# Will this change to a Trainium2 kernel pass its check?

The kernel runs 3 model parts in a row (electra, cnx2, lstm) on the 8 cores of one Trainium2 chip. It is written with Tile and Bass and kept as a source tree under src/, which a build step joins into one file. The check builds it, runs it in the instruction-level simulator with the race detector on, and compares the outputs with a reference. The source before the change passes.

## The change

~~~diff
--- a/src/cnx2/layer.py
+++ b/src/cnx2/layer.py
@@ -2,7 +2,7 @@
 from src.common.exchange import Mail
 from src.common.pe import spin
 def run(env, s, loads):
-    h_mail, y_mail = ([Mail(env, f"c_{n}{h}", renew=h == 0) for h in range(2)] for n in "hy")
+    h_mail, y_mail = ([Mail(env, f"c_{n}{h}", renew=h == 1) for h in range(2)] for n in "hy")
     z_mail = Mail(env, "c_z", renew=True)
     def load(mail):
         env.stream.issue(s, loads.pop(0), gate=(mail.sent, mail.sent.n))
@@ -16,7 +16,7 @@
         prepare.fold_up(env, s, b)
         if b == 0:
             prepare.diagonals(env, s, 1, 2, 5)
-        load(h_mail[0])
+        load(h_mail[1])
         spin(env, s, (1, 0), 3)
         s.need(env.nc.tensor, f"c_wup{b}")
         spin(env, s, (1, 0), 2)
@@ -30,10 +30,8 @@
             prepare.diagonals(env, s, 1, 5, 7)
         response.scale(env, s)
         ffn.down(env, s, b, y_mail)
-        load(y_mail[0])
-        spin(env, s, (3, 1), 2)
-        y_mail[0].sent.hold(env.nc.tensor, y_mail[0].sent.n)
-        spin(env, s, (3, 1), 2)
+        load(y_mail[1])
+        spin(env, s, (3, 1), 3)
         finish.add(env, s, b == 1)
     for h in range(2):
         s.need(env.nc.gpsimd, f"c_y1{h}")
--- a/src/common/views.py
+++ b/src/common/views.py
@@ -5,8 +5,6 @@
     return bass.AP(ap.tensor, ap.offset + start * step, [part, [stride * step, count], [step, width]])
 def spread(ap, count):
     return bass.AP(ap.tensor, ap.offset, [*map(list, ap.ap), [0, count]])
-def same(ap, count):
-    return bass.AP(ap.tensor, ap.offset, [list(ap.ap[0]), [0, count]])
 def repeat(ap, count):
     dims = [list(d) for d in ap.ap]
     return bass.AP(ap.tensor, ap.offset, [dims[0], [0, count], *dims[1:]])
--- a/src/lstm/layer.py
+++ b/src/lstm/layer.py
@@ -9,35 +9,37 @@
 from src.lstm.recur import Recurrence
 Act = mybir.ActivationFunctionType
 PLAN = {
-    4: ["0.project"], 5: ["0.flip", "0.share_x"], 6: ["0.scale", "0.up"], 7: ["0.turn", "0.down0"], 8: ["0.down12", "0.share_parts", "1.project"],
-    9: ["1.flip", "1.share_x", "0.total"], 10: ["0.share_out", "1.scale", "1.up"], 11: ["1.turn", "1.down0", "2.project"],
+    4: ["0.project"], 5: ["0.flip", "0.share_x"], 6: ["0.scale"], 7: ["0.up"], 8: ["0.turn", "0.down0", "1.project"],
+    9: ["1.flip", "1.share_x", "0.down12"], 10: ["0.share_parts", "1.scale", "1.up"], 11: ["2.project", "1.turn"],
 }
-TAIL = ["3.project", "2.flip", "2.share_x", "3.flip", "3.share_x", "1.down12", "1.share_parts", "sqrt", "2.scale", "2.up", "3.scale", "3.up",
+TAIL = ["2.flip", "2.share_x", "3.project", "3.flip", "3.share_x", "0.total", "1.down", "0.share_out", "1.share_parts", "sqrt", "2.scale", "2.up",
+        "3.scale", "3.up",
         "2.turn", "3.turn", "2.down", "2.share_parts", "3.down", "3.share_parts", "1.total", "1.share_out", "2.total", "2.share_out",
         "3.total", "3.share_out"]
 RESIDUAL = {1: 0, 2: 1, 7: 2, 9: 3}
-STORES = {4: "l_y1r", 6: "e_y0all", 11: "l_out0"}
-SPINS = {0: 2, 1: 2, 2: 2, 5: 2, 7: 1, 9: 1}
+STORES = {7: "l_y1r", 8: "e_y0all"}
+SPINS = {0: 2, 1: 2, 2: 2, 3: 1}
 def run(env, s, loads):
-    mails = {n: Mail(env, f"l_{n}") for n in ("x0", "x1", "p0", "p1", "p3", "o0", "o1", "o2", "o3")}
-    posts = [Post(env, s, g, steps, mails[f"x{g % 2}"], mails[("p0", "p1", "p0", "p3")[g]], mails[f"o{g}"], g == 3) for g, steps in enumerate(TILES)]
+    mails = {n: Mail(env, f"l_{n}") for n in ("x0", "x1", "p0", "p1", "p2", "p3", "o0", "o1", "o2", "o3")}
+    posts = [Post(env, s, g, steps, mails[f"x{g % 2}"], mails[f"p{g}"], mails[f"o{g}"], g == 3) for g, steps in enumerate(TILES)]
     rec, y0 = Recurrence(env, s), leave.Share(env)
     tables.warm(env, s, Act.Sigmoid)
     rows.gather(env, s)
     for i in range(STEPS):
         step(env, s, rec, posts, i, y0)
         if loads:
-            env.stream.issue(s, loads.pop(0), gate=(s.dve, rec.copied))
+            env.stream.issue(s, loads.pop(0), gate=(rec.mails[i % 2].sent, rec.mails[i % 2].sent.n))
         if i in STORES:
             s.done(s.dve, rec.copied, STORES[i])
     assert not loads
     rec.close()
-    rec.mails[(STEPS - 1) % 2].arrived.hold(env.nc.tensor, rec.arrived[STEPS])
     for name in TAIL:
         if name == "sqrt":
             tables.warm(env, s, Act.Sqrt)
-        else:
-            stage(posts, name)
+            continue
+        if name == "3.project":
+            rec.mails[(STEPS - 1) % 2].arrived.hold(env.nc.tensor, rec.arrived[STEPS])
+        stage(posts, name)
     return posts
 def stage(posts, name):
     g, what = name.split(".")
@@ -59,8 +61,6 @@
         for e in (nc.vector, nc.gpsimd):
             rec.mails[(i - 1) % 2].arrived.hold(e, rec.arrived[i])
         next(p for p in posts if i - 1 in p.steps).keep(i - 1)
-    if i == 6:
-        prepare.mlp_gain(env, s, range(9, 12))
     rec.cell(i)
     if i + 1 < STEPS:
         rec.bias(i + 1)
@@ -73,14 +73,14 @@
     if i == 3:
         prepare.mlp_columns(env, s)
         prepare.mlp_bias(env, s)
-        prepare.mlp_mean(env, s, range(0, 6))
-    if i == 4:
-        prepare.mlp_mean(env, s, range(6, 12))
     for name in PLAN.get(i, []):
         stage(posts, name)
     if i in (4, 5):
-        prepare.mlp_gain(env, s, range(3) if i == 4 else range(3, 9))
-    spin(env, s, (3, 1), SPINS.get(i, 0))
+        prepare.mlp_gain(env, s, range(5) if i == 4 else range(5, 12))
+    if i == 6:
+        prepare.mlp_sums(env, s, range(12), (2, 0))
+    if i in SPINS:
+        spin(env, s, (1, (i + 1) % 2), SPINS[i])
     if i < 3:
         rows.turn(env, s, i)
     if i in RESIDUAL:
--- a/src/lstm/plan.py
+++ b/src/lstm/plan.py
@@ -12,7 +12,7 @@
     ("l_h", (128, V), BF16), ("l_hs", (V, 2, 128), BF16),
 ]
 POST_ROWS = [
-    ("l_staged", (27, 128), BF16), ("l_y1r", (128, 3, 768), BF16), ("l_tr", (128, SLOTS, ROWS), BF16), ("l_X", (128, 2, SLOTS, ROWS), BF16), ("l_z", (128, 2, MID), BF16), ("l_mean", (128, MID), F32),
+    ("l_staged", (27, 128), BF16), ("l_y1r", (128, 3, 768), BF16), ("l_tr", (128, SLOTS, ROWS), BF16), ("l_X", (128, 2, SLOTS, ROWS), BF16), ("l_z", (128, 2, MID), BF16), ("l_sums", (128, MID), F32), ("l_zf", (128, MID), F32),
     ("l_hid", (128, 2, 3, ROWS), BF16), ("l_xT", (UNITS // 2, 2, 2, ROWS), BF16), ("l_xs", (128, 2, UNITS), BF16),
 ]
 POST = [
--- a/src/lstm/post.py
+++ b/src/lstm/post.py
@@ -5,7 +5,7 @@
 from src.lstm.config import BATCH, EPS, MID, SLOTS, UNITS, weight_slot
 Act = mybir.ActivationFunctionType
 HALF = UNITS // 2
-RINGS = {"project": (2, 0), "flip": (2, 1), "up": (3, 0), "turn": (2, 1), "down": ((3, 1), (2, 0), (2, 1)), "total": (3, 0)}
+RINGS = {"project": (3, 1), "flip": (2, 1), "up": (3, 0), "turn": (2, 1), "down": ((3, 0), (2, 0), (2, 1)), "total": (3, 1)}
 LAST = {"project": (0, 0), "flip": (0, 1), "up": (1, 0), "turn": (1, 1), "down": ((0, 0), (0, 1), (1, 0)), "total": (1, 1)}
 class Post:
     def __init__(self, env, s, g, steps, x_mail, p_mail, o_mail, last):
@@ -56,42 +56,49 @@
         self.note("kept_read", (s.pe, m))
         s.pe.hold(nc.vector, m)
         self.need(nc.vector, "xres")
-        x = s.dve(nc.vector.tensor_tensor(out=xo, in0=ps, in1=a["l_xres"][0:r, self.ring, :], op=Op.add))
-        s.give(self.banks["project"], s.dve, x)
-        self.note("xo_made", (s.dve, x))
-        s.dve.hold(nc.scalar, x)
-        s.dve.hold(nc.vector, x)
+        self.before("flipped", nc.vector, 2)
         self.before("x_sent", nc.vector, 2)
-        self.before("flipped", nc.scalar, 2)
-        c = s.act(nc.scalar.activation(a["l_xs"][0:r, self.ring, :], xo, Act.Copy))
-        self.note("xs", (s.act, c))
+        x = [s.dve(nc.vector.tensor_tensor(out=out, in0=ps, in1=a["l_xres"][0:r, self.ring, :], op=Op.add)) for out in (a["l_xs"][0:r, self.ring, :], xo)]
+        s.give(self.banks["project"], s.dve, x[1])
+        self.note("xs", (s.dve, x[0]))
+        self.note("xo_made", (s.dve, x[1]))
+        s.dve.hold(nc.vector, x[1])
         st = s.dve(nc.vector.bn_stats(out=a["l_st"][0:r, self.ring, :], in_=xo))
-        self.note("st", (s.dve, st), (s.act, c))
+        self.note("st", (s.dve, st))
         s.done(s.pe, m, "l_hT", "l_tr", "l_wo")
-        s.done(s.act, c, "l_xs", "l_xo")
-        s.done(s.dve, st, "l_xres", "l_xo", "l_st")
+        s.done(s.dve, st, "l_xres", "l_xo", "l_st", "l_xs")
     def flip(self):
-        a, nc, s, r = self.a, self.nc, self.s, self.r
-        ps, xs = s.take(self.banks["flip"]), a["l_xs"][0:r, self.ring, :]
+        a, nc, s, r, n = self.a, self.nc, self.s, self.r, 2 if self.r > BATCH else 4
+        ps, xs, w = s.take(self.banks["flip"]), a["l_xs"][0:r, self.ring, :], UNITS // n
         self.need(nc.tensor, "xs")
-        for h in range(2):
-            mm = transpose(self.env, ps[0:HALF, r * h:r * h + r], xs[:, HALF * h:HALF * h + HALF], a["ident"][0:r, 0:r])
+        for h in range(n):
+            mm = transpose(self.env, ps[0:w, r * h:r * h + r], xs[:, w * h:w * h + w], a["ident"][0:r, 0:r])
         m = s.pe(mm)
         self.note("flipped", (s.pe, m))
-        s.pe.hold(nc.vector, m)
-        self.before("x_sent", nc.vector, 2)
-        c = s.dve(nc.vector.tensor_copy(out=a["l_xT"][:, self.ring, :, 0:r], in_=ps[0:HALF, 0:2 * r].rearrange("p (h r) -> p h r", h=2)))
-        s.give(self.banks["flip"], s.dve, c)
-        self.note("xT", (s.dve, c))
+        s.pe.hold(nc.scalar, m)
+        self.before("x_sent", nc.scalar, 2)
+        out = a["l_xT"][0:w, self.ring, :, :].rearrange("p h r -> p (h r)")[:, 0:n * r]
+        c = s.act(nc.scalar.activation(out, ps[0:w, 0:n * r], Act.Copy))
+        s.give(self.banks["flip"], s.act, c)
+        self.note("xT", (s.act, c))
         s.done(s.pe, m, "l_xs", "ident")
-        s.done(s.dve, c, "l_xT")
+        s.done(s.act, c, "l_xT")
+    def X(self):
+        x = self.a["l_X"][:, self.ring, :, :].rearrange("p s r -> p (s r)")
+        if self.r == BATCH:
+            return x[:, 0:SLOTS * BATCH].rearrange("p (k f) -> p k f", k=3)
+        return x[:, 0:SLOTS * self.r].rearrange("p (s r) -> p s r", s=SLOTS)
     def share_x(self):
         a, env, nc, mail, r, i = self.a, self.env, self.nc, self.x_mail, self.r, self.ring
         self.need(nc.gpsimd, "st")
         self.need(nc.gpsimd, "xT")
         mail.send(env, a["l_stall"][0:r, i, :, :], a["l_st"][0:r, i, :], "repeat", "R p f -> S p R f")
-        for h in range(2):
-            m = mail.send(env, a["l_X"][:, i, 6 * h:6 * h + 6, 0:r], a["l_xT"][:, i, h, 0:r], "repeat", "R (k q) f -> S (q R) k f", k=6, q=16)
+        x, xT = self.X(), a["l_xT"][:, i, :, :].rearrange("p h r -> p (h r)")
+        if r == BATCH:
+            m = mail.send(env, x, xT[0:UNITS // 4, 0:4 * r], "repeat", "R (k q) f -> S (q R) k f", k=3, q=16)
+        else:
+            for h in range(2):
+                m = mail.send(env, x[:, 6 * h:6 * h + 6, :], xT[:, r * h:r * h + r], "repeat", "R (k q) f -> S (q R) k f", k=6, q=16)
         self.note("x", (mail.arrived, m))
         self.note("x_sent", (mail.sent, mail.sent.n))
         env.stream.hold(nc.gpsimd, "l_bmd")
@@ -113,17 +120,23 @@
         ps = s.take(self.banks["up"])[0:r, 0:MID]
         self.need(nc.tensor, "x")
         s.need(nc.tensor, "l_wmup")
+        x = self.X()
         for k in range(SLOTS):
-            mm = nc.tensor.matmul(ps, lhsT=a["l_X"][:, i, k, 0:r], rhs=a["l_wmup"][:, k, :], start=k == 0, stop=k == SLOTS - 1)
+            lhs, w = (x[:, k // 4, BATCH * (k % 4):BATCH * (k % 4) + BATCH], weight_slot(k)) if r == BATCH else (x[:, k, :], k)
+            mm = nc.tensor.matmul(ps, lhsT=lhs, rhs=a["l_wmup"][:, w, :], start=k == 0, stop=k == SLOTS - 1)
         m = s.pe(mm)
         s.pe.hold(nc.vector, m)
         self.need(nc.vector, "scale")
+        s.need(nc.vector, "l_sums")
         self.before("turned", nc.vector, 2)
-        z = s.dve(nc.vector.tensor_scalar_mul(a["l_z"][0:r, i, :], ps, a["l_mv"][0:r, i, 2:3]))
-        s.give(self.banks["up"], s.dve, z)
+        z, mv = a["l_zf"][0:r, :], a["l_mv"][0:r, i, :]
+        m2 = s.dve(nc.vector.scalar_tensor_tensor(out=z, in0=a["l_sums"][0:r, :], scalar=mv[:, 0:1], in1=ps, op0=Op.mult, op1=Op.add))
+        s.give(self.banks["up"], s.dve, m2)
+        s.dve.hold(nc.vector, m2)
+        z = s.dve(nc.vector.tensor_scalar_mul(a["l_z"][0:r, i, :], z, mv[:, 2:3]))
         self.note("z", (s.dve, z))
         s.done(s.pe, m, "l_X", "l_wmup")
-        s.done(s.dve, z, "l_z", "l_mv")
+        s.done(s.dve, z, "l_z", "l_zf", "l_mv", "l_sums")
     def turn(self):
         a, nc, s, r, i = self.a, self.nc, self.s, self.r, self.ring
         ps = s.take(self.banks["turn"])[:, 0:3 * r].rearrange("p (m r) -> p m r", m=3)
@@ -137,13 +150,12 @@
         self.before("hid_read", nc.scalar, 2)
         for m in range(3):
             h = s.act(nc.scalar.activation(a["l_hid"][:, i, m, 0:r], ps[:, m, :], Act.Relu, bias=a["l_bmup"][:, m:m + 1]))
+            self.note(f"hid{m}_", (s.act, h))
         s.give(self.banks["turn"], s.act, h)
-        self.note("hid", (s.act, h))
         s.done(s.pe, mark, "l_z", "ident")
         s.done(s.act, h, "l_hid", "l_bmup")
     def down(self, ns=range(3)):
         a, nc, s, r, i = self.a, self.nc, self.s, self.r, self.ring
-        self.need(nc.tensor, "hid")
         self.env.stream.hold(nc.tensor, "l_wmdown")
         for e in (nc.scalar, nc.vector):
             self.before("p_sent", e, 2)
@@ -151,6 +163,7 @@
             bank = self.banks["down"][n]
             ps = s.take(bank)[0:r, :]
             for m in range(3):
+                self.need(nc.tensor, f"hid{m}_")
                 mm = nc.tensor.matmul(ps, lhsT=a["l_hid"][:, i, m, 0:r], rhs=a["l_wmdown"][:, m, 512 * n:512 * n + 512], start=m == 0, stop=m == 2)
             m = s.pe(mm)
             out = a["l_psend"][0:r, i, 512 * n:512 * n + 512]
--- a/src/lstm/prepare.py
+++ b/src/lstm/prepare.py
@@ -1,8 +1,9 @@
+from concourse import mybir
 from concourse.alu_op_type import AluOpType as Op
 from src.common import columns, fold
 from src.common.arena import BF16
-from src.common.views import same
-from src.lstm.config import BATCH, H, MID, SLOTS, V, weight_slot
+from src.lstm.config import BATCH, MID, SLOTS, V, weight_slot
+Act = mybir.ActivationFunctionType
 def initial(env, s, bank):
     nc, a = env.nc, env.arena
     env.stream.hold(nc.gpsimd, "l_h0")
@@ -37,23 +38,27 @@
     env.stream.hold(nc.tensor, "l_wmup")
     s.need(nc.tensor, "l_colb")
     m = fold.bias(env, s, a["l_wmup"], SLOTS, 3, colb[:, 12:24], col[:, 24:27], a["l_bmup"][:], (3, 1))
-    s.note("l_bmup", (s.dve, m))
-def mlp_mean(env, s, ks):
-    nc, a, colb = env.nc, env.arena, env.arena["l_colb"]
-    ps = (s.take((3, 0)) if ks[0] == 0 else a.banks[3][:, 0, :])[:, 0:MID]
+    s.note("l_bmup", (s.dve, m), (s.pe, s.pe.n))
+    s.done(s.pe, s.pe.n, "l_colb")
+def mlp_gain(env, s, ks):
+    a = env.arena
+    s.need(env.nc.scalar, "l_bmup", "l_colb")
     for k in ks:
-        mm = nc.tensor.matmul(ps, lhsT=same(colb[:, k:k + 1], 128), rhs=a["l_wmup"][:, k, :], start=k == 0, stop=k == SLOTS - 1)
+        w = a["l_wmup"][:, k, :]
+        m = s.act(env.nc.scalar.activation(w, w, Act.Copy, scale=a["l_col"][:, k:k + 1]))
+    s.note("l_wmup", (s.act, m))
+    s.done(s.act, m, "l_wmup", "l_col")
+def mlp_sums(env, s, ks, bank):
+    nc, a = env.nc, env.arena
+    ps = (s.take(bank) if ks[0] == 0 else a.banks[bank[0]][:, bank[1], :])[:, 0:MID]
+    s.need(nc.tensor, "l_wmup")
+    for k in ks:
+        mm = nc.tensor.matmul(ps, lhsT=a["ones"][:], rhs=a["l_wmup"][:, k, :], start=k == 0, stop=k == SLOTS - 1)
     if ks[-1] == SLOTS - 1:
         s.pe.hold(nc.vector, s.pe(mm))
-        m = s.dve(nc.vector.tensor_scalar(out=a["l_mean"][:], in0=ps, scalar1=1.0 / H, scalar2=None, op0=Op.mult))
-        s.give((3, 0), s.dve, m)
-        s.dve.hold(nc.vector, m)
-        s.done(s.pe, s.pe.n, "l_colb")
-def mlp_gain(env, s, ks):
-    a, nc = env.arena, env.nc
-    for k in ks:
-        w = a["l_wmup"][:, k, :]
-        m = s.dve(nc.vector.scalar_tensor_tensor(out=w, in0=w, scalar=a["l_col"][:, k:k + 1], in1=a["l_mean"][:], op0=Op.mult, op1=Op.subtract))
-    s.note("l_wmup", (s.dve, m))
-    s.done(s.dve, m, "l_wmup", "l_col", "l_mean")
+        m = s.dve(nc.vector.tensor_scalar(out=a["l_sums"][:], in0=ps, scalar1=-1.0, scalar2=None, op0=Op.mult))
+        s.give(bank, s.dve, m)
+        s.note("l_sums", (s.dve, m))
+        s.done(s.pe, s.pe.n, "ones", "l_wmup")
+        s.done(s.dve, m, "l_sums")
 
--- a/src/lstm/recur.py
+++ b/src/lstm/recur.py
@@ -7,7 +7,7 @@
 G = 4 * V
 class Recurrence:
     def __init__(self, env, s):
-        self.env, self.s, self.mails = env, s, [Mail(env, f"l_h{i}") for i in range(2)]
+        self.env, self.s, self.mails = env, s, [Mail(env, f"l_h{i}", renew=True) for i in range(2)]
         self.arrived, self.updated = {}, {}
     def bank(self, i):
         return self.env.arena.banks[0][:, i % 2, 0:G]
--- a/src/schedule.py
+++ b/src/schedule.py
@@ -31,8 +31,8 @@
                     lambda i: ((lloads.state(env), cloads.small(env, 1)), (thin("pool", 18, 32),))[i])
         w_in, mlp = lloads.w_in(env), lloads.mlp(env)
         wo, up, md = mlp[0:8], mlp[8:16], mlp[16:19]
-        pauses = [w0[1:] + w1[0:1], w1[1:] + w_in[0:2], w_in[2:6], w_in[6:8] + wo[0:4], wo[4:8] + up[0:4], up[4:8] + lloads.mlp_small(env),
-                  md[0:1], md[1:2], md[2:3]]
+        pauses = [w0[1:] + wo[0:3], w1[0:1] + w_in[0:2], w1[1:] + w_in[2:4], w_in[4:6] + wo[3:5], w_in[6:8] + wo[5:8], [],
+                  lloads.mlp_small(env) + up[0:3], up[3:6], up[6:8], md[0:1], md[1:2], md[2:3]]
         cnx2.run(env, s, pauses)
         posts = lstm.run(env, s, pauses)
         banks = [b[:] for b in env.arena.banks]
~~~

## Review

What do Mail, its renew flag and its sent counter do?

~~~text
$ cat -n src/common/exchange.py | sed -n '1,28p'
1	from src.common.lines import Line
2	ARRIVED = 16
3	class Mail:
4	    def __init__(self, env, name, renew=False):
5	        self.name, self.renew, self.outs = name, renew, []
6	        self.arrived = Line(env.tc, f"{name}_in", ARRIVED, fresh=True)
7	        env.transfers.append(self.arrived)
8	        self.own(env)
9	    def own(self, env):
10	        self.sent = Line(env.tc, f"{self.name}_out{len(self.outs) or ''}", env.nc.gpsimd.remote_dma_broadcast_local_sem_inc)
11	        self.outs.append(self.sent)
12	        env.transfers.append(self.sent)
13	    def send(self, env, dst, src, kind, pattern, **sizes):
14	        if self.renew and self.sent.n:
15	            self.own(env)
16	        env.nc.gpsimd.remote_dma_broadcast_einops(dst, src, self.arrived.sem, self.sent.sem, sizes=sizes or None, **{kind: pattern})
17	        self.arrived.n += ARRIVED
18	        self.sent.n += self.sent.step
19	        return self.arrived.n
20	    def close(self, s, dst, src):
21	        s.done(self.arrived, self.arrived.n, *dst)
22	        for sent in self.outs:
23	            s.done(sent, sent.n, *src)
24	def hello(env, s):
25	    a, mail = env.arena, Mail(env, "hello")
26	    s.need(env.nc.gpsimd, "half")
27	    mail.send(env, a["hello"][:].rearrange("p (r f) -> p r f", f=1), a["half"][0:1, 0:1], "repeat", "R p f -> S p R f")
28	    mail.close(s, ["hello"], ["half"])
~~~

How do the marks, need, done, note, give and take of the shared lines object work, and which waits do they emit?

~~~text
$ cat -n src/common/lines.py | sed -n '1,45p'
1	from contextlib import contextmanager
2	class Line:
3	    def __init__(self, tc, name, step=1, fresh=False):
4	        self.sem, self.step, self.n, self.name = tc.alloc_semaphore(name, fresh=fresh), step, 0, name
5	    def __call__(self, inst):
6	        inst.then_inc(self.sem, self.step)
7	        self.n += self.step
8	        return self.n
9	    def hold(self, engine, mark):
10	        engine.wait_ge(self.sem, mark)
11	class Section:
12	    def __init__(self, env, done):
13	        self.env, self.done_at, self.board, self.credit = env, done, {}, {}
14	        self.pe, self.act, self.dve, self.pool = env.lines
15	    def done(self, line, mark, *names):
16	        whole = [self.env.arena[n][:] if isinstance(n, str) else self.env.arena.pair_of(n) for n in names]
17	        self.done_at.setdefault((line.sem, mark), []).extend(whole)
18	    def close_lines(self):
19	        for line in (*self.env.lines, *self.env.transfers):
20	            if line.n:
21	                self.done_at.setdefault((line.sem, line.n), [])
22	    def note(self, name, *marks):
23	        self.board[name] = marks
24	    def need(self, engine, *names):
25	        for name in names:
26	            for line, mark in self.board[name]:
27	                line.hold(engine, mark)
28	    def meet(self, *engines):
29	        for engine in engines:
30	            for line in self.env.lines:
31	                line.hold(engine, line.n)
32	    def give(self, bank, line, mark):
33	        self.credit[bank] = (line, mark)
34	    def take(self, bank):
35	        if bank in self.credit:
36	            line, mark = self.credit.pop(bank)
37	            line.hold(self.env.nc.tensor, mark)
38	        return self.env.arena.banks[bank[0]][:, bank[1], :]
39	@contextmanager
40	def section(env, name):
41	    done = {}
42	    with env.tc.tile_critical(name=name, done=done):
43	        sec = Section(env, done)
44	        yield sec
45	        sec.close_lines()
~~~

In what order do the steps, the post stages and the loads stand?

~~~text
$ cat -n src/lstm/layer.py | sed -n '1,80p'
1	from concourse import mybir
2	from src.common import tables
3	from src.common.exchange import Mail
4	from src.common.pe import spin
5	from src.electra import leave
6	from src.lstm import prepare, rows
7	from src.lstm.config import SLOTS, STEPS, TILES
8	from src.lstm.post import Post
9	from src.lstm.recur import Recurrence
10	Act = mybir.ActivationFunctionType
11	PLAN = {
12	    4: ["0.project"], 5: ["0.flip", "0.share_x"], 6: ["0.scale", "0.up"], 7: ["0.turn", "0.down0"], 8: ["0.down12", "0.share_parts", "1.project"],
13	    9: ["1.flip", "1.share_x", "0.total"], 10: ["0.share_out", "1.scale", "1.up"], 11: ["1.turn", "1.down0", "2.project"],
14	}
15	TAIL = ["3.project", "2.flip", "2.share_x", "3.flip", "3.share_x", "1.down12", "1.share_parts", "sqrt", "2.scale", "2.up", "3.scale", "3.up",
16	        "2.turn", "3.turn", "2.down", "2.share_parts", "3.down", "3.share_parts", "1.total", "1.share_out", "2.total", "2.share_out",
17	        "3.total", "3.share_out"]
18	RESIDUAL = {1: 0, 2: 1, 7: 2, 9: 3}
19	STORES = {4: "l_y1r", 6: "e_y0all", 11: "l_out0"}
20	SPINS = {0: 2, 1: 2, 2: 2, 5: 2, 7: 1, 9: 1}
21	def run(env, s, loads):
22	    mails = {n: Mail(env, f"l_{n}") for n in ("x0", "x1", "p0", "p1", "p3", "o0", "o1", "o2", "o3")}
23	    posts = [Post(env, s, g, steps, mails[f"x{g % 2}"], mails[("p0", "p1", "p0", "p3")[g]], mails[f"o{g}"], g == 3) for g, steps in enumerate(TILES)]
24	    rec, y0 = Recurrence(env, s), leave.Share(env)
25	    tables.warm(env, s, Act.Sigmoid)
26	    rows.gather(env, s)
27	    for i in range(STEPS):
28	        step(env, s, rec, posts, i, y0)
29	        if loads:
30	            env.stream.issue(s, loads.pop(0), gate=(s.dve, rec.copied))
31	        if i in STORES:
32	            s.done(s.dve, rec.copied, STORES[i])
33	    assert not loads
34	    rec.close()
35	    rec.mails[(STEPS - 1) % 2].arrived.hold(env.nc.tensor, rec.arrived[STEPS])
36	    for name in TAIL:
37	        if name == "sqrt":
38	            tables.warm(env, s, Act.Sqrt)
39	        else:
40	            stage(posts, name)
41	    return posts
42	def stage(posts, name):
43	    g, what = name.split(".")
44	    getattr(posts[int(g)], what)()
45	def step(env, s, rec, posts, i, y0):
46	    nc = env.nc
47	    if i == 0:
48	        env.stream.hold(nc.tensor, "l_bin", "l_win", "l_wback")
49	        s.need(nc.tensor, "part", "l_start")
50	        rec.bias(0)
51	        rec.gates_h(0, stop=False)
52	        s.need(nc.tensor, "y1t_first0")
53	        rec.gates_x(0, (0, 1, 2, 6, 7, 8))
54	        s.need(nc.tensor, "y1t_first1")
55	        rec.ready = s.pe(rec.gates_x(0, (3, 4, 5, 9, 10, 11), stop=True))
56	        s.need(nc.tensor, "y1t")
57	    else:
58	        rec.gates_h(i)
59	        for e in (nc.vector, nc.gpsimd):
60	            rec.mails[(i - 1) % 2].arrived.hold(e, rec.arrived[i])
61	        next(p for p in posts if i - 1 in p.steps).keep(i - 1)
62	    if i == 6:
63	        prepare.mlp_gain(env, s, range(9, 12))
64	    rec.cell(i)
65	    if i + 1 < STEPS:
66	        rec.bias(i + 1)
67	        rec.gates_x(i + 1, range(0, 8))
68	    rec.share(i)
69	    if i < 4:
70	        y0.quarter(s, i)
71	    if i + 1 < STEPS:
72	        rec.gates_x(i + 1, range(8, SLOTS))
73	    if i == 3:
74	        prepare.mlp_columns(env, s)
75	        prepare.mlp_bias(env, s)
76	        prepare.mlp_mean(env, s, range(0, 6))
77	    if i == 4:
78	        prepare.mlp_mean(env, s, range(6, 12))
79	    for name in PLAN.get(i, []):
80	        stage(posts, name)
~~~

In src/lstm/layer.py line 30, loads are gated on the DVE mark rec.copied, and Mail allocates a new sent line at each renewed send (exchange.py lines 14-15). How do share_x, scale, up, turn and down in the post file wait and mark?

~~~text
$ cat -n src/lstm/post.py | sed -n '81,160p'
81	        s.pe.hold(nc.vector, m)
82	        self.before("x_sent", nc.vector, 2)
83	        c = s.dve(nc.vector.tensor_copy(out=a["l_xT"][:, self.ring, :, 0:r], in_=ps[0:HALF, 0:2 * r].rearrange("p (h r) -> p h r", h=2)))
84	        s.give(self.banks["flip"], s.dve, c)
85	        self.note("xT", (s.dve, c))
86	        s.done(s.pe, m, "l_xs", "ident")
87	        s.done(s.dve, c, "l_xT")
88	    def share_x(self):
89	        a, env, nc, mail, r, i = self.a, self.env, self.nc, self.x_mail, self.r, self.ring
90	        self.need(nc.gpsimd, "st")
91	        self.need(nc.gpsimd, "xT")
92	        mail.send(env, a["l_stall"][0:r, i, :, :], a["l_st"][0:r, i, :], "repeat", "R p f -> S p R f")
93	        for h in range(2):
94	            m = mail.send(env, a["l_X"][:, i, 6 * h:6 * h + 6, 0:r], a["l_xT"][:, i, h, 0:r], "repeat", "R (k q) f -> S (q R) k f", k=6, q=16)
95	        self.note("x", (mail.arrived, m))
96	        self.note("x_sent", (mail.sent, mail.sent.n))
97	        env.stream.hold(nc.gpsimd, "l_bmd")
98	        xo = a["l_xo"][0:r, self.g, :]
99	        self.note("xo", (self.s.pool, self.s.pool(nc.gpsimd.tensor_tensor(out=xo, in0=xo, in1=a["l_bmd"][0:r, :], op=Op.add))))
100	        mail.close(self.s, ["l_X", "l_stall"], ["l_xT", "l_st"])
101	        self.s.done(self.s.pool, self.s.pool.n, "l_xo", "l_bmd")
102	    def scale(self):
103	        a, nc, s, r, i = self.a, self.nc, self.s, self.r, self.ring
104	        self.need(nc.vector, "x")
105	        root = "act" if self.last or self.g == 2 else "pool"
106	        m = norm.row_scale(self.env, s, a["l_stall"][0:r, i, :, :].rearrange("p r f -> p (r f)"), 8, a["l_mv"][0:r, i, :], EPS, root=root)
107	        self.note("scale", (s.dve if root == "act" else s.pool, m))
108	        s.done(s.dve, s.dve.n, "l_stall", "l_mv")
109	        s.done(s.pool, s.pool.n, "l_mv", "half")
110	        s.done(s.act, s.act.n, "l_mv")
111	    def up(self):
112	        a, nc, s, r, i = self.a, self.nc, self.s, self.r, self.ring
113	        ps = s.take(self.banks["up"])[0:r, 0:MID]
114	        self.need(nc.tensor, "x")
115	        s.need(nc.tensor, "l_wmup")
116	        for k in range(SLOTS):
117	            mm = nc.tensor.matmul(ps, lhsT=a["l_X"][:, i, k, 0:r], rhs=a["l_wmup"][:, k, :], start=k == 0, stop=k == SLOTS - 1)
118	        m = s.pe(mm)
119	        s.pe.hold(nc.vector, m)
120	        self.need(nc.vector, "scale")
121	        self.before("turned", nc.vector, 2)
122	        z = s.dve(nc.vector.tensor_scalar_mul(a["l_z"][0:r, i, :], ps, a["l_mv"][0:r, i, 2:3]))
123	        s.give(self.banks["up"], s.dve, z)
124	        self.note("z", (s.dve, z))
125	        s.done(s.pe, m, "l_X", "l_wmup")
126	        s.done(s.dve, z, "l_z", "l_mv")
127	    def turn(self):
128	        a, nc, s, r, i = self.a, self.nc, self.s, self.r, self.ring
129	        ps = s.take(self.banks["turn"])[:, 0:3 * r].rearrange("p (m r) -> p m r", m=3)
130	        self.need(nc.tensor, "z")
131	        for m in range(3):
132	            mm = transpose(self.env, ps[:, m, :], a["l_z"][0:r, i, 128 * m:128 * m + 128], a["ident"][0:r, 0:r])
133	        mark = s.pe(mm)
134	        self.note("turned", (s.pe, mark))
135	        s.pe.hold(nc.scalar, mark)
136	        s.need(nc.scalar, "l_bmup")
137	        self.before("hid_read", nc.scalar, 2)
138	        for m in range(3):
139	            h = s.act(nc.scalar.activation(a["l_hid"][:, i, m, 0:r], ps[:, m, :], Act.Relu, bias=a["l_bmup"][:, m:m + 1]))
140	        s.give(self.banks["turn"], s.act, h)
141	        self.note("hid", (s.act, h))
142	        s.done(s.pe, mark, "l_z", "ident")
143	        s.done(s.act, h, "l_hid", "l_bmup")
144	    def down(self, ns=range(3)):
145	        a, nc, s, r, i = self.a, self.nc, self.s, self.r, self.ring
146	        self.need(nc.tensor, "hid")
147	        self.env.stream.hold(nc.tensor, "l_wmdown")
148	        for e in (nc.scalar, nc.vector):
149	            self.before("p_sent", e, 2)
150	        for n in ns:
151	            bank = self.banks["down"][n]
152	            ps = s.take(bank)[0:r, :]
153	            for m in range(3):
154	                mm = nc.tensor.matmul(ps, lhsT=a["l_hid"][:, i, m, 0:r], rhs=a["l_wmdown"][:, m, 512 * n:512 * n + 512], start=m == 0, stop=m == 2)
155	            m = s.pe(mm)
156	            out = a["l_psend"][0:r, i, 512 * n:512 * n + 512]
157	            if n == 1:
158	                s.pe.hold(nc.scalar, m)
159	                mark = (s.act, s.act(nc.scalar.activation(out, ps, Act.Copy)))
160	            else:
~~~

In what order do cell, share, bias and gates_x use the banks and the mails, and what is rec.copied?

~~~text
$ cat -n src/lstm/recur.py | sed -n '1,69p'
1	from concourse import mybir
2	from concourse.alu_op_type import AluOpType as Op
3	from src.common.arena import BF16
4	from src.common.exchange import Mail
5	from src.lstm.config import BATCH, CT, SLOTS, V, XK, weight_slot
6	Act = mybir.ActivationFunctionType
7	G = 4 * V
8	class Recurrence:
9	    def __init__(self, env, s):
10	        self.env, self.s, self.mails = env, s, [Mail(env, f"l_h{i}") for i in range(2)]
11	        self.arrived, self.updated = {}, {}
12	    def bank(self, i):
13	        return self.env.arena.banks[0][:, i % 2, 0:G]
14	    def gates(self, i, lhs, w, slots, start=False, stop=False):
15	        ps = self.bank(i)
16	        for c in slots:
17	            for j in range(CT):
18	                mm = self.env.nc.tensor.matmul(ps[BATCH * j:BATCH * j + BATCH, :].rearrange("p (g v) -> p g v", g=4), lhsT=lhs(c),
19	                                               rhs=w(c)[:, :, V * j:V * j + V], start=start and c == 0, stop=stop and c == slots[-1])
20	        return mm
21	    def bias(self, i):
22	        a = self.env.arena
23	        self.s.take((0, i % 2))
24	        return self.gates(i, lambda c: a["part"][:], lambda c: a["l_bin"][:], [0], start=True)
25	    def gates_x(self, i, slots, stop=False):
26	        a = self.env.arena
27	        return self.gates(i, lambda c: a["y1t"][:, c % XK, BATCH * i:BATCH * i + BATCH], lambda c: a["l_win"][:, c, :, :], slots, stop=stop)
28	    def gates_h(self, i, stop=True):
29	        a, nc = self.env.arena, self.env.nc
30	        if i in self.arrived:
31	            self.mails[(i - 1) % 2].arrived.hold(nc.tensor, self.arrived[i])
32	        mm = self.gates(i, lambda c: a["l_hT"][:, i, BATCH * c:BATCH * c + BATCH], lambda c: a["l_wback"][:, weight_slot(c), :, :], range(SLOTS), stop=stop)
33	        self.ready = self.s.pe(mm) if stop else None
34	    def cell(self, i):
35	        s, nc, a = self.s, self.env.nc, self.env.arena
36	        ps, gc, m2 = self.bank(i), a["l_gc"], a["l_m"]
37	        iff, o = a["l_if"][:, i % 2, :], a["l_o"][:, i % 2, :]
38	        s.pe.hold(nc.scalar, self.ready)
39	        s.act(nc.scalar.activation(gc[:, 0:V], ps[:, 2 * V:3 * V], Act.Tanh))
40	        m = s.act(nc.scalar.activation(iff, ps[:, 0:2 * V], Act.Sigmoid))
41	        s.act.hold(nc.vector, m)
42	        p = s.dve(nc.vector.tensor_tensor(out=m2[:], in0=iff, in1=gc[:], op=Op.mult))
43	        s.give((0, i % 2), s.act, s.act(nc.scalar.activation(o, ps[:, 3 * V:4 * V], Act.Sigmoid)))
44	        s.dve.hold(nc.vector, p)
45	        u = s.dve(nc.vector.tensor_tensor(out=gc[:, V:2 * V], in0=m2[:, 0:V], in1=m2[:, V:2 * V], op=Op.add))
46	        s.dve.hold(nc.scalar, u)
47	        t = s.act(nc.scalar.activation(a["l_tc"][:], gc[:, V:2 * V], Act.Tanh))
48	        s.act.hold(nc.vector, t)
49	        self.updated[i] = s.dve(nc.vector.tensor_tensor(out=a["l_h"][:], in0=o, in1=a["l_tc"][:], op=Op.mult))
50	    def share(self, i):
51	        env, s, nc, a = self.env, self.s, self.env.nc, self.env.arena
52	        pt, hs, mail = s.take((1, i % 2)).bitcast(BF16)[0:V, 0:128], a["l_hs"][:, i % 2, :], self.mails[i % 2]
53	        s.dve.hold(nc.tensor, self.updated[i])
54	        m = s.pe(nc.tensor.transpose(pt, a["l_h"][:], a["ident"][:]))
55	        s.pe.hold(nc.vector, m)
56	        mail.sent.hold(nc.vector, mail.sent.n)
57	        m = s.dve(nc.vector.tensor_copy(out=hs, in_=pt))
58	        s.give((1, i % 2), s.dve, m)
59	        s.dve.hold(nc.gpsimd, m)
60	        self.copied = m
61	        dst = a["l_hT"][:, i + 1, :].rearrange("p (k f) -> p k f", k=3)
62	        self.arrived[i + 1] = mail.send(env, dst, hs, "repeat", "R (k q) f -> S (q R) k f", k=3, q=16)
63	    def close(self):
64	        s = self.s
65	        s.done(s.pe, s.pe.n, "l_hT", "l_wback", "l_win", "y1t", "l_bin", "part", "l_h")
66	        s.done(s.act, s.act.n, "l_if", "l_o", "l_gc", "l_tc")
67	        s.done(s.dve, s.dve.n, "l_if", "l_o", "l_gc", "l_m", "l_tc", "l_h", "l_hs")
68	        for mail in self.mails:
69	            mail.close(s, ["l_hT"], ["l_hs"])
~~~

Which engine reads l_colb, l_col and l_wmup before the change?

~~~text
$ cat -n src/lstm/prepare.py | sed -n '1,58p'
1	from concourse.alu_op_type import AluOpType as Op
2	from src.common import columns, fold
3	from src.common.arena import BF16
4	from src.common.views import same
5	from src.lstm.config import BATCH, H, MID, SLOTS, V, weight_slot
6	def initial(env, s, bank):
7	    nc, a = env.nc, env.arena
8	    env.stream.hold(nc.gpsimd, "l_h0")
9	    h0 = a["l_h0p"][:].rearrange("b (s c) -> b s c", s=SLOTS)
10	    m = s.pool(nc.gpsimd.tensor_copy(out=h0.rearrange("b s (q r) -> b s q r", r=8), in_=a["l_h0"][:].rearrange("b (r s q) -> b s q r", r=8, q=16)))
11	    s.done(s.pool, m, "l_h0", "l_h0p")
12	    ps = s.take(bank).bitcast(BF16)
13	    s.pool.hold(nc.tensor, m)
14	    for c in range(SLOTS):
15	        mm = nc.tensor.transpose(ps[:, BATCH * c:BATCH * c + BATCH], h0[:, weight_slot(c), :], a["ident"][0:BATCH, 0:BATCH])
16	    m = s.pe(mm)
17	    s.pe.hold(nc.vector, m)
18	    m2 = s.dve(nc.vector.tensor_copy(out=a["l_hT"][:, 0, :], in_=ps[:, 0:SLOTS * BATCH]))
19	    s.give(bank, s.dve, m2)
20	    env.stream.hold(nc.vector, "l_c0")
21	    last = s.dve(nc.vector.tensor_copy(out=a["l_gc"][:, V:2 * V], in_=a["l_c0"][:]))
22	    s.note("l_start", (s.dve, last))
23	    s.done(s.pe, m, "l_h0p")
24	    s.done(s.dve, last, "l_c0")
25	def mlp_columns(env, s):
26	    nc, a = env.nc, env.arena
27	    env.stream.hold(nc.vector, "l_stage")
28	    out, src = a["l_staged"], a["l_stage"]
29	    s.dve(nc.vector.tensor_copy(out=out[:], in_=src[:]))
30	    s.dve.hold(nc.vector, s.dve.n)
31	    m = s.dve(nc.vector.tensor_copy(out=out[0:2 * SLOTS, :].rearrange("n (q r) -> n q r", r=8), in_=src[0:2 * SLOTS, :].rearrange("n (r q) -> n q r", r=8)))
32	    s.dve.hold(nc.tensor, m)
33	    s.done(s.dve, m, "l_stage")
34	    columns.turn(env, s, "l_staged", 27, (3, 1), "l_col", "l_colb")
35	def mlp_bias(env, s):
36	    nc, a, col, colb = env.nc, env.arena, env.arena["l_col"], env.arena["l_colb"]
37	    env.stream.hold(nc.tensor, "l_wmup")
38	    s.need(nc.tensor, "l_colb")
39	    m = fold.bias(env, s, a["l_wmup"], SLOTS, 3, colb[:, 12:24], col[:, 24:27], a["l_bmup"][:], (3, 1))
40	    s.note("l_bmup", (s.dve, m))
41	def mlp_mean(env, s, ks):
42	    nc, a, colb = env.nc, env.arena, env.arena["l_colb"]
43	    ps = (s.take((3, 0)) if ks[0] == 0 else a.banks[3][:, 0, :])[:, 0:MID]
44	    for k in ks:
45	        mm = nc.tensor.matmul(ps, lhsT=same(colb[:, k:k + 1], 128), rhs=a["l_wmup"][:, k, :], start=k == 0, stop=k == SLOTS - 1)
46	    if ks[-1] == SLOTS - 1:
47	        s.pe.hold(nc.vector, s.pe(mm))
48	        m = s.dve(nc.vector.tensor_scalar(out=a["l_mean"][:], in0=ps, scalar1=1.0 / H, scalar2=None, op0=Op.mult))
49	        s.give((3, 0), s.dve, m)
50	        s.dve.hold(nc.vector, m)
51	        s.done(s.pe, s.pe.n, "l_colb")
52	def mlp_gain(env, s, ks):
53	    a, nc = env.arena, env.nc
54	    for k in ks:
55	        w = a["l_wmup"][:, k, :]
56	        m = s.dve(nc.vector.scalar_tensor_tensor(out=w, in0=w, scalar=a["l_col"][:, k:k + 1], in1=a["l_mean"][:], op0=Op.mult, op1=Op.subtract))
57	    s.note("l_wmup", (s.dve, m))
58	    s.done(s.dve, m, "l_wmup", "l_col", "l_mean")
~~~

How many pauses does cnx2.run consume, and on which mail lines are they gated?

~~~text
$ cat -n src/cnx2/layer.py | sed -n '1,44p'
1	from src.cnx2 import conv, ffn, finish, prepare, response
2	from src.common.exchange import Mail
3	from src.common.pe import spin
4	def run(env, s, loads):
5	    h_mail, y_mail = ([Mail(env, f"c_{n}{h}", renew=h == 0) for h in range(2)] for n in "hy")
6	    z_mail = Mail(env, "c_z", renew=True)
7	    def load(mail):
8	        env.stream.issue(s, loads.pop(0), gate=(mail.sent, mail.sent.n))
9	    s.meet(env.nc.scalar, env.nc.vector)
10	    for b in range(2):
11	        conv.norm(env, s, conv.conv(env, s, b, lambda k: k % 4 if b == 0 else k))
12	        conv.share(env, s, h_mail)
13	        if b == 0:
14	            finish.enter(env, s)
15	        finish.residual(env, s, b)
16	        prepare.fold_up(env, s, b)
17	        if b == 0:
18	            prepare.diagonals(env, s, 1, 2, 5)
19	        load(h_mail[0])
20	        spin(env, s, (1, 0), 3)
21	        s.need(env.nc.tensor, f"c_wup{b}")
22	        spin(env, s, (1, 0), 2)
23	        ffn.up(env, s, b)
24	        response.share(env, s, b, z_mail)
25	        load(z_mail)
26	        spin(env, s, (3, 0), 2)
27	        s.need(env.nc.tensor, "c_gs")
28	        spin(env, s, (3, 0), 2)
29	        if b == 0:
30	            prepare.diagonals(env, s, 1, 5, 7)
31	        response.scale(env, s)
32	        ffn.down(env, s, b, y_mail)
33	        load(y_mail[0])
34	        spin(env, s, (3, 1), 2)
35	        y_mail[0].sent.hold(env.nc.tensor, y_mail[0].sent.n)
36	        spin(env, s, (3, 1), 2)
37	        finish.add(env, s, b == 1)
38	    for h in range(2):
39	        s.need(env.nc.gpsimd, f"c_y1{h}")
40	        m = h_mail[h].send(env, env.arena["y1all"][:, h, :, :], env.arena["c_y1"][:, h, :], "repeat", "R p f -> S p R f")
41	        s.note(f"y1all{h}", (h_mail[h].arrived, m))
42	        h_mail[h].close(s, [f"c_hall{h}", "y1all"], [f"c_h{h}", "c_y1"])
43	        y_mail[h].close(s, ["c_recv"], ["c_send"])
44	    z_mail.close(s, ["c_sizes"], ["c_ssq"])
~~~

cnx2.run pops six pauses (layer.py lines 19, 25, 33, twice), so all of w_in and wo is issued before the LSTM and up in its steps 0 to 2. What are TILES, STEPS, ROWS and weight_slot?

~~~text
$ cat -n src/lstm/config.py | sed -n '1,10p'
1	STEPS, BATCH, H = 12, 32, 1536
2	UNITS, CT, V = 192, 4, 48
3	SLOTS = 12
4	XK = 6
5	MID = 384
6	TILES = (range(0, 4), range(4, 8), range(8, 11), range(11, 12))
7	ROWS = 128
8	EPS = 1e-5
9	def weight_slot(c):
10	    return 3 * (c % CT) + c // CT
~~~

The LSTM tiles have 128, 128, 96 and 32 rows. How does norm use the engines?

~~~text
$ grep -rnE . src/common/norm.py
1:from concourse import mybir
2:from concourse.alu_op_type import AluOpType as Op
3:Act = mybir.ActivationFunctionType
4:STAT = 6
5:def row_chunk_stats(env, s, stats, i, x):
6:    return s.dve(env.nc.vector.bn_stats(out=stats[:, STAT * i:STAT * i + STAT], in_=x))
7:def row_scale(env, s, stats, chunks, mv, eps, root="act"):
8:    nc, dve = env.nc, s.dve
9:    dve.hold(nc.vector, dve.n)
10:    m = dve(nc.vector.bn_aggr(out=mv[:, 0:2], in_=stats[:, 0:STAT * chunks]))
11:    if root == "act":
12:        dve.hold(nc.scalar, m)
13:        s.need(nc.scalar, "eps5")
14:        m = s.act(nc.scalar.activation(mv[:, 1:2], mv[:, 1:2], Act.Sqrt, bias=env.eps(eps, mv.shape[0])))
15:        s.act.hold(nc.vector, m)
16:        return dve(nc.vector.reciprocal(mv[:, 2:3], mv[:, 1:2]))
17:    dve.hold(nc.vector, m)
18:    m = dve(nc.vector.tensor_scalar(out=mv[:, 1:2], in0=mv[:, 1:2], scalar1=eps, scalar2=None, op0=Op.add))
19:    dve.hold(nc.gpsimd, m)
20:    s.need(nc.gpsimd, "half")
21:    return s.pool(nc.gpsimd.tensor_tensor(out=mv[:, 2:3], in0=mv[:, 1:2], in1=env.arena["half"][0:mv.shape[0], 0:1], op=Op.pow))
22:def row_normal(env, s, out, x, mv):
23:    return s.dve(env.nc.vector.tensor_scalar(out=out, in0=x, scalar1=mv[:, 0:1], scalar2=mv[:, 2:3], op0=Op.subtract, op1=Op.mult))
~~~

Are waits on the y mails ordered with their later sends?

~~~text
$ cat -n src/cnx2/ffn.py | sed -n '36,72p'
36	    s.done(pe, pe.n, "c_hall0", "c_hall1", f"c_wup{b}")
37	    s.done(act, g, f"c_bup{b}")
38	    s.done(dve, dve.n, "c_junk", "c_ssq")
39	def down(env, s, b, mail):
40	    nc, a, pe, act, dve = env.nc, env.arena, s.pe, s.act, s.dve
41	    ps = [s.take((k // 2, k % 2)) for k in range(KT)]
42	    w, evac, ls = a[f"c_wdown{b}"], [], a[f"c_col{b}"][:, COL["ls"]:COL["ls"] + KT]
43	    env.stream.hold(nc.tensor, f"c_wdown{b}")
44	    s.need(nc.tensor, "c_hid_0")
45	    for k in range(KT):
46	        nc.tensor.matmul(ps[k][:, PAD:PAD + POS], lhsT=w[:, 0, 128 * k:128 * k + 128], rhs=a["c_hid"][:, 0, :], start=True, stop=False)
47	    s.need(nc.tensor, "c_hid_1", "c_hid_2")
48	    for e in (nc.scalar, nc.vector):
49	        mail[0].sent.hold(e, mail[0].sent.n)
50	        mail[1].sent.hold(e, mail[1].sent.n)
51	    for k in range(KT):
52	        for m in (1, 2):
53	            mm = nc.tensor.matmul(ps[k][:, PAD:PAD + POS], lhsT=w[:, m, 128 * k:128 * k + 128], rhs=a["c_hid"][:, m, :], start=False, stop=m == 2)
54	        mark = pe(mm)
55	        src = windows(ps[k], 0, OWN, 8, WIN)
56	        dst = a["c_send"][:, k // HK, :, :].rearrange("p s (k t) -> p s k t", k=HK)[:, :, k % HK, :]
57	        if k % 2 == 0:
58	            pe.hold(nc.scalar, mark)
59	            evac.append((act, act(nc.scalar.activation(dst, src, Act.Copy, scale=ls[:, k:k + 1]))))
60	        else:
61	            pe.hold(nc.vector, mark)
62	            evac.append((dve, dve(nc.vector.tensor_scalar_mul(dst, src, ls[:, k:k + 1]))))
63	        s.give((k // 2, k % 2), *evac[k])
64	        if k % HK == HK - 1:
65	            h = k // HK
66	            for line, m in evac[-2:]:
67	                line.hold(nc.gpsimd, m)
68	            arrived = mail[h].send(env, a["c_recv"][:, h, :, :], a["c_send"][:, h, :, :].rearrange("p s f -> p (s f)"), "rearrange", "R p (S f) -> S p R f")
69	            s.note(f"c_recv{h}", (mail[h].arrived, arrived))
70	    s.done(pe, pe.n, f"c_wdown{b}", "c_hid")
71	    s.done(act, act.n, "c_send", f"c_col{b}")
72	    s.done(dve, dve.n, "c_send", f"c_col{b}")
~~~

In ffn.py lines 48-68 each y send follows evacuations of ACT and DVE that stand after the waits of lines 49-50, so unrenewed y_mail[0] is ordered. How does spin treat its bank, and what does transpose emit?

~~~text
$ grep -rnE . src/common/pe.py
1:def zero(env, bank):
2:    a = env.arena
3:    return env.nc.tensor.matmul(bank, lhsT=a["ones"][:], rhs=a["zeros"][:], start=True, stop=True)
4:def spin(env, s, bank, n):
5:    a, ps = env.arena, s.take(bank)
6:    for _ in range(n):
7:        for j in range(4):
8:            env.nc.tensor.matmul(ps[32 * j:32 * j + 32, :], lhsT=a["ones"][:, 0:32], rhs=a["zeros"][:], start=True, stop=True)
9:def transpose(env, out, src, ident):
10:    return env.nc.tensor.matmul(out, lhsT=src, rhs=ident, start=True, stop=True)
~~~

spin takes a bank and gives none back (pe.py line 5), so PE order covers the next user. Do other files still use the deleted helper same, and in what order are the cnx2 weights loaded?

~~~text
$ grep -rnE '\bsame\b|l_mean|c_wup|e_weights_free|cloads|def (weights|small)|import \(?.*views|"down|c_wdown|l_out0' src
src/electra/ffn.py:63:    s.note("e_weights_free", (pe, pe.n))
src/cnx2/layer.py:21:        s.need(env.nc.tensor, f"c_wup{b}")
src/cnx2/ffn.py:10:    s.need(nc.tensor, f"c_wup{b}", "ones", "zeros")
src/cnx2/ffn.py:18:            mm = nc.tensor.matmul(ps[m].rearrange("p (r t) -> p r t", t=OWN), lhsT=a[f"c_wup{b}"][:, k, 128 * m:128 * m + 128],
src/cnx2/ffn.py:36:    s.done(pe, pe.n, "c_hall0", "c_hall1", f"c_wup{b}")
src/cnx2/ffn.py:42:    w, evac, ls = a[f"c_wdown{b}"], [], a[f"c_col{b}"][:, COL["ls"]:COL["ls"] + KT]
src/cnx2/ffn.py:43:    env.stream.hold(nc.tensor, f"c_wdown{b}")
src/cnx2/ffn.py:70:    s.done(pe, pe.n, f"c_wdown{b}", "c_hid")
src/cnx2/prepare.py:19:    nc, a, col, w = env.nc, env.arena, env.arena[f"c_col{b}"], env.arena[f"c_wup{b}"]
src/cnx2/prepare.py:20:    env.stream.hold(nc.tensor, f"c_wup{b}")
src/cnx2/prepare.py:24:    s.note(f"c_wup{b}", (s.dve, m))
src/cnx2/prepare.py:26:    s.done(s.dve, m, f"c_wup{b}", f"c_bup{b}", f"c_col{b}")
src/cnx2/loads.py:3:def small(env, b):
src/cnx2/loads.py:7:def weights(env, b):
src/cnx2/loads.py:9:    return [Load(f"c_wup{b}", a[f"c_wup{b}"][:], ins[f"cnx2_w_up{b}"].rearrange("(k p) c -> p k c", p=128)),
src/cnx2/loads.py:10:            Load(f"c_wdown{b}", a[f"c_wdown{b}"][:], ins[f"cnx2_w_down{b}"].rearrange("(m p) c -> p m c", p=128))]
src/schedule.py:2:from src.cnx2 import loads as cloads
src/schedule.py:28:        w0, w1 = (cloads.weights(env, b) for b in range(2))
src/schedule.py:29:        electra.run(env, s, cloads.small(env, 0),
src/schedule.py:31:                    lambda i: ((lloads.state(env), cloads.small(env, 1)), (thin("pool", 18, 32),))[i])
src/common/views.py:8:def same(ap, count):
src/lstm/layer.py:19:STORES = {4: "l_y1r", 6: "e_y0all", 11: "l_out0"}
src/lstm/plan.py:15:    ("l_staged", (27, 128), BF16), ("l_y1r", (128, 3, 768), BF16), ("l_tr", (128, SLOTS, ROWS), BF16), ("l_X", (128, 2, SLOTS, ROWS), BF16), ("l_z", (128, 2, MID), BF16), ("l_mean", (128, MID), F32),
src/lstm/prepare.py:4:from src.common.views import same
src/lstm/prepare.py:45:        mm = nc.tensor.matmul(ps, lhsT=same(colb[:, k:k + 1], 128), rhs=a["l_wmup"][:, k, :], start=k == 0, stop=k == SLOTS - 1)
src/lstm/prepare.py:48:        m = s.dve(nc.vector.tensor_scalar(out=a["l_mean"][:], in0=ps, scalar1=1.0 / H, scalar2=None, op0=Op.mult))
src/lstm/prepare.py:56:        m = s.dve(nc.vector.scalar_tensor_tensor(out=w, in0=w, scalar=a["l_col"][:, k:k + 1], in1=a["l_mean"][:], op0=Op.mult, op1=Op.subtract))
src/lstm/prepare.py:58:    s.done(s.dve, m, "l_wmup", "l_col", "l_mean")
src/lstm/post.py:8:RINGS = {"project": (2, 0), "flip": (2, 1), "up": (3, 0), "turn": (2, 1), "down": ((3, 1), (2, 0), (2, 1)), "total": (3, 0)}
src/lstm/post.py:9:LAST = {"project": (0, 0), "flip": (0, 1), "up": (1, 0), "turn": (1, 1), "down": ((0, 0), (0, 1), (1, 0)), "total": (1, 1)}
src/lstm/post.py:151:            bank = self.banks["down"][n]
src/build.py:5:modules may use the same name. Not supported: "import *", imports of src modules inside a function, look-ups of a
~~~

The helper same has its one user in prepare.py line 45, which the change removes; cnx2/loads.py lines 9-10 list c_wup, then c_wdown. The count of semaphores in use was not read and stays open. Does the changed kernel pass the check?

## Verdict

1. Loads: cnx2.run pops six pauses. c_wup1 is issued before fold_up of block 1, w_in and wo before the LSTM, up in steps 0 to 2, before mlp_bias at step 3.
2. Mails: y_mail[0] loses renewal, but the ACT and DVE waits at ffn.py lines 49-50 stand before evacuations that its next send awaits. The gates wait on y_mail[1], h_mail[1] and l_h lines, now renewed.
3. l_wmup: the ACT gain waits for the fold through the added PE mark; mlp_sums waits for the gain; up waits for l_sums.
4. Values: mv column 0 is the mean, so (product minus mean times sum) times scale equals the old form. For 32 rows, slot k pairs with weight_slot(k) = 3*(k%4)+k//4, as the four 48-unit quarters place it.
5. Banks: take and give cover each move to (3,1), (3,0) and (2,0); from step 1, spin on (1,(i+1)%2) takes the credit of the share of step i-1 and PE order covers the rest.
6. Reuse of l_X: 0.up at step 7 and 1.up at step 10 precede the h sends that 2.share_x and 3.share_x depend on.
7. Open: the semaphore supply (about twelve more) and the semantics of the moved STORES marks were not read. Both are weighed as small risks.

Forecast: passes.

## The check

~~~text
tile_stack_electra_cnx2_lstm.py: 41 modules, 1658 lines
Relative error of output 0 in the simulator: 4.167e-03
Relative error of output 1 in the simulator: 5.171e-03
Relative error of output 2 in the simulator: 6.088e-03
1 passed
~~~

## What the pass rests on

The changed kernel passed, so the new gates of src/lstm/layer.py on the l_h sent lines hold. Each gate puts a wait of the sync queue on a line that the send two steps later would share without renewal. Does the renewal in src/lstm/recur.py guard those waits?

The change gates the loads after LSTM steps 0 to 5 with sync-queue waits on rec.mails[i % 2].sent. renew=True gives each send its own semaphore. Without it, the send of step i+2 increments the semaphore on which the sync queue waits for step i. The DVE wait in share orders that send after the former send, but nothing orders it after the wait of the sync queue. The race detector should likely report a SemaphoreRace on l_h0_out or l_h1_out.

~~~diff
--- a/src/lstm/recur.py
+++ b/src/lstm/recur.py
@@ -7,7 +7,7 @@
 G = 4 * V
 class Recurrence:
     def __init__(self, env, s):
-        self.env, self.s, self.mails = env, s, [Mail(env, f"l_h{i}", renew=True) for i in range(2)]
+        self.env, self.s, self.mails = env, s, [Mail(env, f"l_h{i}") for i in range(2)]
         self.arrived, self.updated = {}, {}
     def bank(self, i):
         return self.env.arena.banks[0][:, i % 2, 0:G]
~~~

The build should succeed and the run should likely fail with a SemaphoreRace that names l_h0_out or l_h1_out, between a wait of the sync queue and the increment of the send two steps later.

~~~text
tile_stack_electra_cnx2_lstm.py: 41 modules, 1658 lines
Relative error of output 0 in the simulator: 4.167e-03
Relative error of output 1 in the simulator: 5.171e-03
Relative error of output 2 in the simulator: 6.088e-03
1 passed
~~~

The kernel passed without the renewal, so the forecast SemaphoreRace did not appear and the renewal is not what the result rests on. The other candidate is the wait that the change splits per chunk in down: ACT writes l_hid, PE reads it. Does that wait alone order the two?

In the changed src/lstm/post.py, turn writes three chunks of l_hid on ACT and notes each as hid0_, hid1_ and hid2_, and down makes PE wait for chunk m just before its matmul. For post 0 at step 8, down0 follows turn at once on PE, and bank (3, 0) is released by an earlier DVE mark of up. Without the need, no semaphore orders the Relu writes before the first matmuls, so PE should read l_hid before it is written.

~~~diff
--- a/src/lstm/post.py
+++ b/src/lstm/post.py
@@ -163,7 +163,7 @@
             bank = self.banks["down"][n]
             ps = s.take(bank)[0:r, :]
             for m in range(3):
-                self.need(nc.tensor, f"hid{m}_")
+                pass
                 mm = nc.tensor.matmul(ps, lhsT=a["l_hid"][:, i, m, 0:r], rhs=a["l_wmdown"][:, m, 512 * n:512 * n + 512], start=m == 0, stop=m == 2)
             m = s.pe(mm)
             out = a["l_psend"][0:r, i, 512 * n:512 * n + 512]
~~~

The build should succeed and the run should likely fail on l_hid with PE as reader and ACT as writer: a RaceCondition of the race detector, or an uninitialized read if the byte check comes first.

~~~text
tile_stack_electra_cnx2_lstm.py: 41 modules, 1658 lines
E   concourse.bass_interp.WorkerFailure: Worker process crashed during simulation: 1 (exit code 1), 2 (exit code 1), 3 (exit code 1), 4 (exit code 1), 5 (exit code 1), 6 (exit code 1), 7 (exit code 1), 8 (exit code 1)
E   Worker 1 raised RuntimeError: Attempt to read data for sbuf tensor timed_kernel/l_hid_143 (id: 54) accessed memory that's potentially conflicting with
E     - timed_kernel/e_wdown_131 (debug: Some(OpDebugInfo(OpDebugInfoData { op_name: None, tensorizer_id: None, filename: Some("tile_stack_electra_cnx2_lstm.py"), lineno: Some(22), bass_funcname: Some("common_arena__Arena.stack"), kernel_name: Some("test_tile_stack_electra_cnx2_lstm:timed_kernel"), 
E    [len(self.mem_ids) = 141]
E   caused by RuntimeError: in instruction I-3250: OpDebugInfo(OpDebugInfoData { op_name: None, tensorizer_id: None, filename: Some("tile_stack_electra_cnx2_lstm.py"), lineno: Some(1322), bass_funcname: Some("lstm_post__Post.down"), kernel_name: Some("test_tile_stack_electra_cnx2_lstm:timed_kernel"), 
E   (The other workers' errors are in this exception's `raised`, and on stderr.)
1 failed
~~~

## Why

The changed kernel passes. The runs isolate one part: in src/lstm/post.py, turn writes l_hid on ACT and down makes PE wait for each chunk's mark. Without those waits, the read of l_hid in down met bytes conflicting with e_wdown. The load order, bank moves and l_sums are not isolated.

The first try slipped in saying that nothing orders the later l_h send after the sync queue's wait: up[6:8] is loaded behind the gate of step 2, and PE waits for l_wmup in mlp_bias at step 3, before the send of step 4. Without the renewal the kernel passed; for the other gates the runs do not show why.

In these runs the kernel held where PE waited for ACT's writes of l_hid before the matmuls in down, and failed where it did not.

Read before the verdict: src/common/exchange.py:1-28, src/common/lines.py:1-45, src/lstm/layer.py:1-80, src/lstm/post.py:81-160, src/lstm/recur.py:1-69, src/lstm/prepare.py:1-58, src/cnx2/layer.py:1-44, src/lstm/config.py:1-10, src/cnx2/ffn.py:36-72.
